# Will this change to a Trainium2 kernel pass its check?

The kernel runs 3 model parts in a row (siglip, confl, internlm) on the 8 cores of one Trainium2 chip. It is written with Tile and Bass and kept as a source tree under src/, which a build step joins into one file. The check builds it, runs it in the instruction-level simulator with the race detector on, and compares the outputs with a reference. The source before the change passes.

## The change

~~~diff
--- a/src/common/attention.py
+++ b/src/common/attention.py
@@ -4,20 +4,21 @@
 ACT = mybir.ActivationFunctionType
 AX = mybir.AxisListType
 COMBOS = 8
-PV = ((2, 3), (4, 7))
+SCORES = (0, 1, 3)
+PV = ((2, 2), (4, 7))
 def score(nc, a, s, n, i, q, k):
-    if n + i > 1:
-        nc.tensor.wait_ge(s.at_e, n + i - 1)
-    nc.tensor.matmul(a.f32(i % 2), q(i % 2, i // 2), k(i % 2), start=True, stop=True).then_inc(s.at_s, 1)
+    if n + i > 2:
+        nc.tensor.wait_ge(s.at_e, n + i - 2)
+    nc.tensor.matmul(a.f32(SCORES[i % 3]), q(i % 2, i // 2), k(i % 2), start=True, stop=True).then_inc(s.at_s, 1)
 def peak(nc, a, s, n, i):
     nc.vector.wait_ge(s.at_s, n + i + 1)
-    nc.vector.tensor_reduce(a["sm"][:, i % 4, 0:1], a.f32(i % 2), AX.X, ALU.max, negate=True).then_inc(s.at_m, 1)
+    nc.vector.tensor_reduce(a["sm"][:, i % 4, 0:1], a.f32(SCORES[i % 3]), AX.X, ALU.max, negate=True).then_inc(s.at_m, 1)
 def power(nc, a, s, n, i):
     sm = a["sm"][:, i % 4, :]
     nc.scalar.wait_ge(s.at_m, n + i + 1)
     if n + i > 2:
         nc.scalar.wait_ge(s.at_t, n + i - 2)
-    nc.scalar.activation(a["P"][:, i % 3, :], a.f32(i % 2), ACT.Exp, bias=sm[:, 0:1], accum_out=sm[:, 1:2]).then_inc(s.at_e, 1)
+    nc.scalar.activation(a["P"][:, i % 3, :], a.f32(SCORES[i % 3]), ACT.Exp, bias=sm[:, 0:1], accum_out=sm[:, 1:2]).then_inc(s.at_e, 1)
 def scale(nc, a, s, n, i):
     sm = a["sm"][:, i % 4, :]
     nc.vector.wait_ge(s.at_e, n + i + 1)
@@ -40,8 +41,8 @@
         nc.scalar.wait_ge(s.at_v, n + i - 1)
     nc.scalar.copy(a["PT"][:, i % 2, :], a.f32(5 + i % 2)).then_inc(s.at_c, 1)
 def region(a, i, dh, rows):
-    lo = rows * (i % 2)
-    return a.bank[PV[i // 4][i % 2]][lo : lo + dh, 0:256]
+    lo, col = rows * (i % 2), 0 if rows or i // 4 else 256 * (i % 2)
+    return a.bank[PV[i // 4][i % 2]][lo : lo + dh, col : col + 256]
 def weigh(nc, a, s, n, i, v, dh, rows):
     nc.tensor.wait_ge(s.at_c, n + i + 1)
     c0 = (i // 2 % 2) * 128
@@ -56,19 +57,21 @@
     score(nc, a, s, n, 0, q, k)
     peak(nc, a, s, n, 0)
     power(nc, a, s, n, 0)
-    score(nc, a, s, n, 1, q, k)
-    peak(nc, a, s, n, 1)
+    for i in (1, 2):
+        score(nc, a, s, n, i, q, k)
+        peak(nc, a, s, n, i)
     warm(nc, a, idle, PV[0][0])
     for i in range(COMBOS + 2):
         if i + 1 < COMBOS:
             power(nc, a, s, n, i + 1)
         if i < COMBOS:
             scale(nc, a, s, n, i)
-        if i in (5, 6):
-            out(nc, a, s, n, i - 3, mix, bias, dh, rows)
-        if i + 2 < COMBOS:
-            score(nc, a, s, n, i + 2, q, k)
-            peak(nc, a, s, n, i + 2)
+        if i == 6:
+            for j in (2, 3):
+                out(nc, a, s, n, j, mix, bias, dh, rows)
+        if i + 3 < COMBOS:
+            score(nc, a, s, n, i + 3, q, k)
+            peak(nc, a, s, n, i + 3)
         if 0 < i <= COMBOS:
             keep(nc, a, s, n, i - 1)
         if i > 1:
--- a/src/confl/attn.py
+++ b/src/confl/attn.py
@@ -3,6 +3,7 @@
 from src.confl.config import D, DH, W
 def run(nc, a, s, stream, n, outs, pieces, k0):
     nc.tensor.wait_ge(s.rot_dve, 7)
+    nc.tensor.wait_ge(s.rot_act, 4)
     rows = lambda hd: slice(64 * hd, 64 * hd + 64)
     q = lambda hd, t: a["qT"][:, hd, t * 128 : t * 128 + 128]
     k = lambda hd: a["kT"][:, 0, :]
@@ -10,8 +11,8 @@
     mix = lambda hd, h: a["mixT"][rows(hd), 0, h * 256 : h * 256 + 256]
     out = lambda h: project(nc, a, s, stream, h, outs, tuple(x + 2 * h * y for x, y in zip(pieces, (2, 1, 1))))
     half0 = out(0)
-    rest = lambda: (nc.tensor.wait_ge(s.rot_dve, 8), nc.tensor.wait_ge(s.rot_act, 4))
-    attention.run(nc, a, s, n, q, k, v, mix, lambda hd: 0.0, DH, 64, 5, {1: [rest], 8: half0[0:2], 9: half0[2:4]})
+    rest = lambda: nc.tensor.wait_ge(s.rot_dve, 8)
+    attention.run(nc, a, s, n, q, k, v, mix, lambda hd: 0.0, DH, 64, 5, {0: [rest], 8: half0[0:2], 9: half0[2:4]})
     own.seed(nc, a, s, 0, k0, W)
     mlp.down(out(1), {})
     own.seed(nc, a, s, 1, k0, W)
~~~

## Review

The diff changes score buffering in src/common/attention.py from two PSUM banks to three and moves the PV regions. This look reads lines 1-80 of that file: which waits guard each score bank, each PV region and each tile, and who increments the semaphores?

~~~text
$ cat -n src/common/attention.py | sed -n '1,80p'
1	from concourse import mybir
2	from src.common.warm import warm
3	ALU = mybir.AluOpType
4	ACT = mybir.ActivationFunctionType
5	AX = mybir.AxisListType
6	COMBOS = 8
7	PV = ((2, 3), (4, 7))
8	def score(nc, a, s, n, i, q, k):
9	    if n + i > 1:
10	        nc.tensor.wait_ge(s.at_e, n + i - 1)
11	    nc.tensor.matmul(a.f32(i % 2), q(i % 2, i // 2), k(i % 2), start=True, stop=True).then_inc(s.at_s, 1)
12	def peak(nc, a, s, n, i):
13	    nc.vector.wait_ge(s.at_s, n + i + 1)
14	    nc.vector.tensor_reduce(a["sm"][:, i % 4, 0:1], a.f32(i % 2), AX.X, ALU.max, negate=True).then_inc(s.at_m, 1)
15	def power(nc, a, s, n, i):
16	    sm = a["sm"][:, i % 4, :]
17	    nc.scalar.wait_ge(s.at_m, n + i + 1)
18	    if n + i > 2:
19	        nc.scalar.wait_ge(s.at_t, n + i - 2)
20	    nc.scalar.activation(a["P"][:, i % 3, :], a.f32(i % 2), ACT.Exp, bias=sm[:, 0:1], accum_out=sm[:, 1:2]).then_inc(s.at_e, 1)
21	def scale(nc, a, s, n, i):
22	    sm = a["sm"][:, i % 4, :]
23	    nc.vector.wait_ge(s.at_e, n + i + 1)
24	    nc.vector.reciprocal(sm[:, 2:3], sm[:, 1:2]).then_inc(s.at_r, 1)
25	    nc.gpsimd.wait_ge(s.at_r, n + i + 1)
26	    if n + i > 2:
27	        nc.gpsimd.wait_ge(s.at_t, n + i - 2)
28	    nc.gpsimd.tensor_scalar(a["inverse"][:, i % 3, :], a["ident"][:, :], sm[:, 2:3], None, ALU.mult).then_inc(s.at_p, 1)
29	def turn(nc, a, s, n, i):
30	    t, P, ps = nc.tensor, a["P"][:, i % 3, :], a.f32(5 + i % 2)
31	    t.wait_ge(s.at_p, n + i + 1)
32	    if n + i > 1:
33	        t.wait_ge(s.at_c, n + i - 1)
34	    for c in range(4):
35	        x = t.matmul(ps[:, c * 128 : c * 128 + 128], P[:, c * 128 : c * 128 + 128], a["inverse"][:, i % 3, :], start=True, stop=True, skip_group_check=True)
36	    x.then_inc(s.at_t, 1)
37	def keep(nc, a, s, n, i):
38	    nc.scalar.wait_ge(s.at_t, n + i + 1)
39	    if n + i > 1:
40	        nc.scalar.wait_ge(s.at_v, n + i - 1)
41	    nc.scalar.copy(a["PT"][:, i % 2, :], a.f32(5 + i % 2)).then_inc(s.at_c, 1)
42	def region(a, i, dh, rows):
43	    lo = rows * (i % 2)
44	    return a.bank[PV[i // 4][i % 2]][lo : lo + dh, 0:256]
45	def weigh(nc, a, s, n, i, v, dh, rows):
46	    nc.tensor.wait_ge(s.at_c, n + i + 1)
47	    c0 = (i // 2 % 2) * 128
48	    po = region(a, i, dh, rows)[:, c0 : c0 + 128]
49	    for c in range(4):
50	        x = nc.tensor.matmul(po, v(c, i % 2), a["PT"][:, i % 2, c * 128 : c * 128 + 128], start=c == 0, stop=c == 3, skip_group_check=True)
51	    x.then_inc(s.at_v, 1)
52	def out(nc, a, s, n, i, mix, bias, dh, rows):
53	    nc.vector.wait_ge(s.at_v, n + i + 1)
54	    nc.vector.tensor_scalar(mix(i % 2, i // 4), region(a, i, dh, rows), bias(i % 2), None, ALU.add).then_inc(s.at_x, 1)
55	def run(nc, a, s, n, q, k, v, mix, bias, dh, rows, idle, between):
56	    score(nc, a, s, n, 0, q, k)
57	    peak(nc, a, s, n, 0)
58	    power(nc, a, s, n, 0)
59	    score(nc, a, s, n, 1, q, k)
60	    peak(nc, a, s, n, 1)
61	    warm(nc, a, idle, PV[0][0])
62	    for i in range(COMBOS + 2):
63	        if i + 1 < COMBOS:
64	            power(nc, a, s, n, i + 1)
65	        if i < COMBOS:
66	            scale(nc, a, s, n, i)
67	        if i in (5, 6):
68	            out(nc, a, s, n, i - 3, mix, bias, dh, rows)
69	        if i + 2 < COMBOS:
70	            score(nc, a, s, n, i + 2, q, k)
71	            peak(nc, a, s, n, i + 2)
72	        if 0 < i <= COMBOS:
73	            keep(nc, a, s, n, i - 1)
74	        if i > 1:
75	            weigh(nc, a, s, n, i - 2, v, dh, rows)
76	            if i > COMBOS - 1:
77	                out(nc, a, s, n, i - 2, mix, bias, dh, rows)
78	        if i < COMBOS:
79	            turn(nc, a, s, n, i)
80	        for step in between.get(i, ()):
~~~

Lines 1-80 show that callers may differ in rows and dh; under the diff bank 3 turns from PV to scores, and head 1's first-half PV moves to bank 2. The diff calls attention.run from src/confl/attn.py. This look asks who else calls it or its helpers, and where the at_ semaphores and rot_act are named elsewhere in src.

~~~text
$ grep -rnE 'attention\.|import attention|rot_act|rot_dve|at_[esmtrpcvx]\b' src
src/common/attention.py:10:        nc.tensor.wait_ge(s.at_e, n + i - 1)
src/common/attention.py:11:    nc.tensor.matmul(a.f32(i % 2), q(i % 2, i // 2), k(i % 2), start=True, stop=True).then_inc(s.at_s, 1)
src/common/attention.py:13:    nc.vector.wait_ge(s.at_s, n + i + 1)
src/common/attention.py:14:    nc.vector.tensor_reduce(a["sm"][:, i % 4, 0:1], a.f32(i % 2), AX.X, ALU.max, negate=True).then_inc(s.at_m, 1)
src/common/attention.py:17:    nc.scalar.wait_ge(s.at_m, n + i + 1)
src/common/attention.py:19:        nc.scalar.wait_ge(s.at_t, n + i - 2)
src/common/attention.py:20:    nc.scalar.activation(a["P"][:, i % 3, :], a.f32(i % 2), ACT.Exp, bias=sm[:, 0:1], accum_out=sm[:, 1:2]).then_inc(s.at_e, 1)
src/common/attention.py:23:    nc.vector.wait_ge(s.at_e, n + i + 1)
src/common/attention.py:24:    nc.vector.reciprocal(sm[:, 2:3], sm[:, 1:2]).then_inc(s.at_r, 1)
src/common/attention.py:25:    nc.gpsimd.wait_ge(s.at_r, n + i + 1)
src/common/attention.py:27:        nc.gpsimd.wait_ge(s.at_t, n + i - 2)
src/common/attention.py:28:    nc.gpsimd.tensor_scalar(a["inverse"][:, i % 3, :], a["ident"][:, :], sm[:, 2:3], None, ALU.mult).then_inc(s.at_p, 1)
src/common/attention.py:31:    t.wait_ge(s.at_p, n + i + 1)
src/common/attention.py:33:        t.wait_ge(s.at_c, n + i - 1)
src/common/attention.py:36:    x.then_inc(s.at_t, 1)
src/common/attention.py:38:    nc.scalar.wait_ge(s.at_t, n + i + 1)
src/common/attention.py:40:        nc.scalar.wait_ge(s.at_v, n + i - 1)
src/common/attention.py:41:    nc.scalar.copy(a["PT"][:, i % 2, :], a.f32(5 + i % 2)).then_inc(s.at_c, 1)
src/common/attention.py:46:    nc.tensor.wait_ge(s.at_c, n + i + 1)
src/common/attention.py:51:    x.then_inc(s.at_v, 1)
src/common/attention.py:53:    nc.vector.wait_ge(s.at_v, n + i + 1)
src/common/attention.py:54:    nc.vector.tensor_scalar(mix(i % 2, i // 4), region(a, i, dh, rows), bias(i % 2), None, ALU.add).then_inc(s.at_x, 1)
src/common/sems.py:1:LOCAL = """zero up_pe up_act dn_pe dn_act dn_dve at_s at_m at_e at_r at_p at_t
src/common/sems.py:2:at_c at_v at_x con_pool con_dve col_act fin fin1 fin2 fin3 res_in
src/common/sems.py:4:v_act v_dve res_pe res_act vec_in cst_dve vec_pe vec_dve rot_pe rot_dve
src/common/sems.py:5:rot_act tab_pe tab_dve norm_in row_in glu_pe glu_act glu_dve cv_pe cv_dve cv_tr
src/confl/attn.py:1:from src.common import attention, mlp, own
src/confl/attn.py:5:    nc.tensor.wait_ge(s.rot_dve, 7)
src/confl/attn.py:13:    rest = lambda: (nc.tensor.wait_ge(s.rot_dve, 8), nc.tensor.wait_ge(s.rot_act, 4))
src/confl/attn.py:14:    attention.run(nc, a, s, n, q, k, v, mix, lambda hd: 0.0, DH, 64, 5, {1: [rest], 8: half0[0:2], 9: half0[2:4]})
src/confl/attn.py:21:    return mlp.steps(nc, a, s, h, pieces, D, lhs, [128], a["cw_o"], [(s.at_x, outs + 2 * h + 2)], stream.at(plan.WO), (1, 3))
src/confl/qkv.py:15:        t.wait_ge(s.rot_dve, 2)
src/confl/qkv.py:23:            h and t.wait_ge(s.rot_act, 1)
src/confl/qkv.py:31:            v.tensor_scalar(raw[:, cols], a.f32(ACC[i], 256), vec("b_k" if i else "b_q"), 1.0 if i else SCALE, ALU.add, ALU.mult).then_inc(s.rot_dve, 1)
src/confl/qkv.py:34:            nc.scalar.activation(a["vraw"][:, h, :], a.f32(ACC[2], 256), ACT.Identity, bias=vec("b_v")).then_inc(s.rot_act, 1)
src/confl/qkv.py:38:        t.wait_ge(s.rot_dve, 4 * h + i + 1)
src/confl/qkv.py:40:    t.wait_ge(s.rot_act, 2 * h + 1)
src/confl/qkv.py:45:    nc.vector.wait_ge(s.at_s, 8)
src/confl/qkv.py:58:            v.tensor_tensor(dst[:, 0, cols], raw[:, cols], t1, ALU.add).then_inc(s.rot_dve, 1)
src/confl/qkv.py:61:            v.tensor_tensor(dst[64:128, 1, cols], raw[64:128, cols], t1[64:128, :], ALU.add).then_inc(s.rot_dve, 1)
(44 lines in all)
~~~

The same lines 1-80 place tiles with a.f32 and a.bank, of whose users elsewhere only src/confl/qkv.py:31 and 34 have been printed. This look asks which lines in src touch banks through those two names or through numbered PSUM banks, so that bank 3 and bank 2 can be followed before and after attention.

~~~text
$ grep -rnE '\.f32\(|\.bank\b|\.bank\[|psum|PSUM' src
src/prologue.py:23:    ps, loaded = a.f32(7, vs.w), (s.vec_in, 16 * len(vs.loads))
src/prologue.py:63:        ps = a.f32(i, vec.w)
src/schedule.py:29:        vectors.keep(nc, a.f32(7, vs.w), a["vecS"][:, 0 : vs.w], (s.vec_pe, 2), s.vec_dve)
src/internlm/mix.py:6:    t, ps = nc.tensor, a.f32(7, 256)
src/internlm/mix.py:26:            x = t.matmul(a.f32(bank), a["mixI"][:, g * 128 : g * 128 + 128], a["iw_o"][:, g, cols], start=g == 0, stop=g == 1)
src/internlm/mix.py:30:        (eng.tensor_copy if n % 2 else eng.copy)(part[:, cols], a.f32(bank)).then_inc(sem, 1)
src/internlm/mix.py:39:    t, ps, recv, y2 = nc.tensor, a.f32(6, 256), flat(a["recv1"]), a["y2"]
src/internlm/spread.py:14:    nc.tensor.matmul(a.f32(BANK, 1), a["gsum"][:, :], a["mv"][:, 1, 0:1], start=True, stop=True).then_inc(s.il_pe, 1)
src/internlm/spread.py:18:    v.tensor_scalar(tot[:, 1:2], a.f32(BANK, 1), -1.0 / 256, -EPS, ALU.mult, ALU.add)
src/internlm/scores.py:8:    t, ps = nc.tensor, a.f32(2, 256)
src/internlm/scores.py:27:        x = t.transpose(a.f32(3, 256)[:, g * 128 : g * 128 + 128], a["sT"][:, g * 128 : g * 128 + 128], a["ident32"][:, :])
src/internlm/scores.py:31:    return a.bank[1][:, 256:258]
src/internlm/scores.py:33:    v, sc = a.f32(3, 256).rearrange("p (g s) -> p g s", g=2), nc.scalar
src/internlm/qkv.py:26:        return t.matmul(a.bank[bank][:, lo : lo + B], a["iw_qkv"][:, c, m * B : m * B + B], tokens.tile(a["hall1"], c, 1), start=start, stop=stop)
src/internlm/qkv.py:33:    nc.scalar.copy(a["vT"][:, :], a.f32(7, B)).then_inc(s.il_act, 1)
src/internlm/qkv.py:47:    turn(nc, a, by_group(a.f32(0, 2 * B)), by_group(a["it1"][:, :]), q).then_inc(s.il_dve, 1)
src/internlm/qkv.py:49:    turn(nc, a, a.f32(1, B), a["it2"][:, 0:B], a["rot"][:, :])
src/common/warm.py:4:        nc.tensor.matmul(a.f32(bank), a["ident"][:, :], zeros, start=True, stop=True, skip_group_check=True)
src/common/arena.py:12:        self.bank = [nc.alloc_psum_tensor(f"bank{i}", [128, 512], F32) for i in range(BANKS)]
src/common/arena.py:21:        return [self.t[n][(slice(None),) * len(self.t[n].shape)] for n in names] + [self.bank[b][:, :] for b in banks]
src/common/arena.py:25:        return self.bank[i][:, 0:n]
src/common/arena.py:27:        return self.bank[i][:, :].bitcast(BF16)[:, 0:n]
src/common/mlp.py:6:    place = lambda m: a.f32((n + m) % 2, 256)[0 : sizes[m], :]
src/common/mlp.py:39:        ps, on_dve = a.f32(2 + q % 2, cols), q in dve
src/common/own.py:11:    return a.f32(BANK + h, W) if k in DIRECT[h] else a["xown"][:, h, 0:W]
src/common/own.py:15:    return a.bank[BANK + h][:, 500:502]
src/common/own.py:17:    t, ps, direct = nc.tensor, a.f32(BANK + h, W), k in DIRECT[h]
src/common/own.py:24:    t, ps, recv, sel = nc.tensor, a.f32(BANK + h, W), a[f"recv{h}"], ones(a, h, k)[0]
src/common/own.py:35:        v.scalar_tensor_tensor(x, a.f32(BANK + h, W), factor, x, ALU.mult, ALU.add)
src/common/attention.py:11:    nc.tensor.matmul(a.f32(i % 2), q(i % 2, i // 2), k(i % 2), start=True, stop=True).then_inc(s.at_s, 1)
src/common/attention.py:14:    nc.vector.tensor_reduce(a["sm"][:, i % 4, 0:1], a.f32(i % 2), AX.X, ALU.max, negate=True).then_inc(s.at_m, 1)
src/common/attention.py:20:    nc.scalar.activation(a["P"][:, i % 3, :], a.f32(i % 2), ACT.Exp, bias=sm[:, 0:1], accum_out=sm[:, 1:2]).then_inc(s.at_e, 1)
src/common/attention.py:30:    t, P, ps = nc.tensor, a["P"][:, i % 3, :], a.f32(5 + i % 2)
src/common/attention.py:41:    nc.scalar.copy(a["PT"][:, i % 2, :], a.f32(5 + i % 2)).then_inc(s.at_c, 1)
src/common/attention.py:44:    return a.bank[PV[i // 4][i % 2]][lo : lo + dh, 0:256]
src/confl/chain.py:9:    v, t, x, y, ps = nc.vector, nc.tensor, a["xown"][:, h, :], a[f"y0_{h}"], a.f32(own.BANK + h, Ws)
src/confl/conv.py:17:        return lambda c, start, stop: t.matmul(a.f32(GLU[h][i], 256), w[:, i, c, :], tokens.half(hall, c), start=start, stop=stop)
src/confl/conv.py:21:    nc.scalar.activation(a["sig"][:, h, :], a.f32(GLU[h][1], 256), ACT.Sigmoid, bias=vec("b_gate")).then_inc(s.glu_act, 1)
src/confl/conv.py:24:    nc.vector.scalar_tensor_tensor(a["uT"][:, 7 + 256 * h : 263 + 256 * h], a.f32(GLU[h][0], 256), vec("b_u"), a["sig"][:, h, :], ALU.add, ALU.mult).then_inc(s.glu_dve, 1)
src/confl/conv.py:30:            x = p.matmul(a.f32(CV[t], 128), a["uT"][:, t * 128 + j : t * 128 + j + 128], a["diag"][:, j, :], start=j == 0, stop=j == TAPS - 1)
(53 lines in all)
~~~

The first grep gave confl/attn.py:14 as a caller and cut the last four of 44 lines; the second showed mlp.py:6 and 39 placing tiles in banks 0 to 3. This look reads the confl caller: which rows, q, k and between steps does it pass, and what precedes and follows them?

~~~text
$ cat -n src/confl/attn.py | sed -n '1,24p'
1	from src.common import attention, mlp, own
2	from src.confl import chain, plan
3	from src.confl.config import D, DH, W
4	def run(nc, a, s, stream, n, outs, pieces, k0):
5	    nc.tensor.wait_ge(s.rot_dve, 7)
6	    rows = lambda hd: slice(64 * hd, 64 * hd + 64)
7	    q = lambda hd, t: a["qT"][:, hd, t * 128 : t * 128 + 128]
8	    k = lambda hd: a["kT"][:, 0, :]
9	    v = lambda c, hd: a["V"][:, c, hd * DH : hd * DH + DH]
10	    mix = lambda hd, h: a["mixT"][rows(hd), 0, h * 256 : h * 256 + 256]
11	    out = lambda h: project(nc, a, s, stream, h, outs, tuple(x + 2 * h * y for x, y in zip(pieces, (2, 1, 1))))
12	    half0 = out(0)
13	    rest = lambda: (nc.tensor.wait_ge(s.rot_dve, 8), nc.tensor.wait_ge(s.rot_act, 4))
14	    attention.run(nc, a, s, n, q, k, v, mix, lambda hd: 0.0, DH, 64, 5, {1: [rest], 8: half0[0:2], 9: half0[2:4]})
15	    own.seed(nc, a, s, 0, k0, W)
16	    mlp.down(out(1), {})
17	    own.seed(nc, a, s, 1, k0, W)
18	    chain.collect(nc, a, s, 0, k0, 1.0, True)
19	def project(nc, a, s, stream, h, outs, pieces):
20	    lhs = lambda m, u: a["mixT"][:, 0, h * 256 + u * 128 : h * 256 + u * 128 + 128]
21	    return mlp.steps(nc, a, s, h, pieces, D, lhs, [128], a["cw_o"], [(s.at_x, outs + 2 * h + 2)], stream.at(plan.WO), (1, 3))
~~~

The first grep showed that qkv.py:45 waits for at_s at 8, inside confl, and that rot_act and rot_dve are incremented at qkv.py:31, 34, 58 and 61. This look reads src/confl/qkv.py: does the earlier wait for rot_act 4 come after its producers, and which banks do they use?

~~~text
$ cat -n src/confl/qkv.py | sed -n '1,70p'
1	from concourse import mybir
2	from src.common import exchange, tokens
3	from src.confl import plan
4	from src.confl.config import K, SCALE
5	ALU = mybir.AluOpType
6	ACT = mybir.ActivationFunctionType
7	ACC, SWAP, VT = (0, 1, 4), (7, 2), 3
8	ORDER = ((0, 1), (1, 0))
9	def project(nc, a, s, stream, h, arrived, copies, vec, hooks={}):
10	    t, v, hall, w = nc.tensor, nc.vector, a[f"hall{h}"], a["cw_qkv"]
11	    cols = slice(h * 256, h * 256 + 256)
12	    for i in range(3):
13	        t.wait_ge(*stream.at(plan.WQ + i))
14	    if h:
15	        t.wait_ge(s.rot_dve, 2)
16	    def acc(i):
17	        return lambda c, start, stop: t.matmul(a.f32(ACC[i], 256), w[:, i, c, :], tokens.half(hall, c), start=start, stop=stop)
18	    both = exchange.chunks(nc, s, h, K, arrived, (acc(0), acc(1)))
19	    for i in range(3):
20	        if i < 2:
21	            x = next(both)
22	        else:
23	            h and t.wait_ge(s.rot_act, 1)
24	            for c in range(K):
25	                x = acc(i)(c, c == 0, c == K - 1)
26	        x.then_inc(s.rot_pe, 1)
27	        hooks.get(i, lambda: None)()
28	        if i < 2:
29	            v.wait_ge(s.rot_pe, 6 * h + i + 1)
30	            raw = a["qraw"] if i == 0 else a["kraw"]
31	            v.tensor_scalar(raw[:, cols], a.f32(ACC[i], 256), vec("b_k" if i else "b_q"), 1.0 if i else SCALE, ALU.add, ALU.mult).then_inc(s.rot_dve, 1)
32	        else:
33	            nc.scalar.wait_ge(s.rot_pe, 6 * h + 3)
34	            nc.scalar.activation(a["vraw"][:, h, :], a.f32(ACC[2], 256), ACT.Identity, bias=vec("b_v")).then_inc(s.rot_act, 1)
35	    t.wait_ge(s.dn_act, copies[0])
36	    t.wait_ge(s.dn_dve, copies[1])
37	    for i in ORDER[h]:
38	        t.wait_ge(s.rot_dve, 4 * h + i + 1)
39	        t.matmul(a.f32(SWAP[i], 256), a["swap"][:, :], (a["qraw"], a["kraw"])[i][:, cols], start=True, stop=True).then_inc(s.rot_pe, 1)
40	    t.wait_ge(s.rot_act, 2 * h + 1)
41	    for u in range(2):
42	        x = t.transpose(a.b16(VT, 256)[:, u * 128 : u * 128 + 128], a["vraw"][:, h, u * 128 : u * 128 + 128], a["ident"][:, :])
43	    x.then_inc(s.rot_pe, 1)
44	def clear(nc, a, s):
45	    nc.vector.wait_ge(s.at_s, 8)
46	    nc.vector.memset(a["qT"][64:128, 0, :], 0.0)
47	    nc.vector.memset(a["qT"][0:64, 1, :], 0.0)
48	def rotate(nc, a, s, h):
49	    v, cols = nc.vector, slice(h * 256, h * 256 + 256)
50	    for n, i in enumerate(ORDER[h]):
51	        raw, dst = ((a["qraw"], a["qT"]), (a["kraw"], a["kT"]))[i]
52	        t1 = a["rt"][:, i, :]
53	        v.wait_ge(s.rot_pe, 6 * h + 4 + n)
54	        v.tensor_tensor(t1, a.f32(SWAP[i], 256), a["sinT"][:, cols], ALU.mult)
55	        v.tensor_tensor(raw[:, cols], raw[:, cols], a["cosT"][:, cols], ALU.mult)
56	        v.drain()
57	        if i:
58	            v.tensor_tensor(dst[:, 0, cols], raw[:, cols], t1, ALU.add).then_inc(s.rot_dve, 1)
59	        else:
60	            v.tensor_tensor(dst[0:64, 0, cols], raw[0:64, cols], t1[0:64, :], ALU.add)
61	            v.tensor_tensor(dst[64:128, 1, cols], raw[64:128, cols], t1[64:128, :], ALU.add).then_inc(s.rot_dve, 1)
62	    nc.scalar.wait_ge(s.rot_pe, 6 * h + 6)
63	    nc.scalar.copy(a["V"][:, 2 * h : 2 * h + 2, 0:128], a.b16(VT, 256).rearrange("p (u e) -> p u e", u=2)).then_inc(s.rot_act, 1)
~~~

The cut list of callers left the rest of src unseen, and attention.run takes dh, rows and bias as arguments. This look asks which lines under src/siglip, a folder that the cut list did not reach, call attention or use its banks or semaphores.

~~~text
$ grep -rnE 'attention|rot_|at_[esmtrpcvx]|f32\(|bank|attn' src/siglip
src/siglip/attn.py:1:from src.common import attention, exchange, mlp
src/siglip/attn.py:18:    attention.run(nc, a, s, 0, q, k, v, mix, lambda hd: a["qkvb"][0:DH, 4 + hd : 5 + hd], DH, 0, 5, {8: half0[0:4], 9: half0[4:7]})
src/siglip/attn.py:23:    ready = [(s.at_x, 2 * h + 1), (s.at_x, 2 * h + 2)]
src/siglip/qkv.py:14:    t, w, ps, bias = nc.tensor, a["sw_qkv"], a.f32(FOLD[part], 6), a["biasA"]
src/siglip/qkv.py:38:    nc.vector.tensor_tensor(a["qkvb"][0:DH, part], a.f32(FOLD[2 * v], 6)[0:DH, part], cols[0:DH, part], ALU.add).then_inc(s.fold_dve, 1)
src/siglip/qkv.py:48:        ps = a.f32(BANKS[g])[0:DH, h * 256 : h * 256 + 256]
src/siglip/qkv.py:58:        ps, b = a.f32(BANKS[g])[0:DH, :], a["qkvb"][0:DH, g : g + 1]
src/siglip/qkv.py:71:        ps = a.f32((u + 2) % 4, QKV)
src/siglip/entry.py:47:        ps, r = a.f32(h, W), slice(32 * h, 32 * h + 32)
~~~

The siglip grep gave attention.run at src/siglip/attn.py:18 with n 0 and rows 0, and src/siglip/qkv.py:71 places tiles in banks (u + 2) % 4. Under the diff score 2 takes bank 3 without any at_e wait at n 0. What orders PE after the readers of bank 3 before line 18?

~~~text
$ cat -n src/siglip/attn.py | sed -n '1,40p'
1	from src.common import attention, exchange, mlp
2	from src.siglip import chain, plan
3	from src.siglip.config import D, DH
4	def run(nc, a, s, stream):
5	    q = lambda hd, t: a["qT"][:, hd, t * 128 : t * 128 + 128]
6	    k = lambda hd: a["kT"][:, hd, :]
7	    v = lambda c, hd: a["V"][:, c, hd * DH : hd * DH + DH]
8	    mix = lambda hd, h: a["mixT"][0:DH, hd, h * 256 : h * 256 + 256]
9	    for sem in (s.qk_dve, s.qk_act, s.v_act, s.v_dve):
10	        nc.tensor.wait_ge(sem, 2)
11	    for load in (plan.BO, plan.BD):
12	        nc.tensor.wait_ge(*stream.at(load))
13	    nc.vector.wait_ge(s.norm_in, 128)
14	    nc.gpsimd.wait_ge(s.v_pe, 4)
15	    exchange.credit(nc, s, s.free, *(a[n][:] for n in ("recv0", "recv1", "hall0", "hall1")))
16	    half0 = project(nc, a, s, stream, 0)
17	    half0.insert(0, lambda: nc.gpsimd.wait_ge(s.free, exchange.ARRIVE))
18	    attention.run(nc, a, s, 0, q, k, v, mix, lambda hd: a["qkvb"][0:DH, 4 + hd : 5 + hd], DH, 0, 5, {8: half0[0:4], 9: half0[4:7]})
19	    mlp.down(project(nc, a, s, stream, 1), {})
20	    chain.collect(nc, a, s, 0)
21	def project(nc, a, s, stream, h):
22	    lhs = lambda m, u: a["mixT"][:, m, h * 256 + u * 128 : h * 256 + u * 128 + 128]
23	    ready = [(s.at_x, 2 * h + 1), (s.at_x, 2 * h + 2)]
24	    return mlp.steps(nc, a, s, h, (6 * h, 2 * h, 4 * h), D, lhs, [128, 128], a["sw_o"], ready, stream.at(plan.WO), (1, 2, 4, 5))
~~~

The siglip grep also placed BANKS, FOLD and (u + 2) % 4 tiles in src/siglip/qkv.py at lines 14 to 71. Hazards so far are bank 3 overwritten early by score 2, bank 2 read while written, and waits that block. Which engine reads each of these banks, and which semaphore does it increment?

~~~text
$ cat -n src/siglip/qkv.py | sed -n '1,80p'
1	from concourse import mybir
2	from src.siglip import plan
3	from src.siglip.config import DH, HEADS, K, QKV, SCALE
4	ALU = mybir.AluOpType
5	ACT = mybir.ActivationFunctionType
6	BANKS = (4, 7, 5, 6)
7	def clear(nc, a, s):
8	    nc.gpsimd.wait_ge(s.vec_pe, 2)
9	    for n in ("sw_o", "qT", "kT", "mixT"):
10	        x = nc.gpsimd.memset(a[n][64:128, :, :], 0.0)
11	    x.then_inc(s.zero, 1)
12	FOLD = (6, 6, 2)
13	def fold(nc, a, s, stream, part):
14	    t, w, ps, bias = nc.tensor, a["sw_qkv"], a.f32(FOLD[part], 6), a["biasA"]
15	    t.wait_ge(s.col_act, 1)
16	    t.wait_ge(*stream.at(plan.WQ + part))
17	    if part == 2:
18	        t.wait_ge(s.n1_evd, 3)
19	    for hd in range(HEADS):
20	        out = ps[0:DH, 2 * part + hd : 2 * part + hd + 1]
21	        for c in range(K):
22	            x = t.matmul(out, w[:, part, c, hd * DH : hd * DH + DH], bias[:, c : c + 1], start=c == 0, stop=c == K - 1, skip_group_check=True)
23	    part and x.then_inc(s.fold_pe, 1)
24	def scale(nc, a, s, stream, i):
25	    nc.vector.wait_ge(s.col_act, 1)
26	    nc.vector.wait_ge(*stream.at(plan.WQ + i))
27	    gain = a["gainA"][:, :].unsqueeze(2).broadcast_to([128, K, QKV])
28	    nc.vector.tensor_tensor(a["sg_qkv"][:, i, :, :], a["sw_qkv"][:, i, :, :], gain, ALU.mult).then_inc(s.fold_w, 1)
29	def scale_k(nc, a, s, stream):
30	    nc.scalar.wait_ge(s.col_act, 1)
31	    nc.scalar.wait_ge(*stream.at(plan.WK))
32	    for c in range(K):
33	        x = nc.scalar.activation(a["sg_qkv"][:, 1, c, :], a["sw_qkv"][:, 1, c, :], ACT.Copy, scale=a["gainA"][:, c : c + 1])
34	    x.then_inc(s.fold_k, 1)
35	def biases(nc, a, s, cols, v):
36	    part = slice(4, 6) if v else slice(0, 4)
37	    nc.vector.wait_ge(s.fold_pe, 1 + v)
38	    nc.vector.tensor_tensor(a["qkvb"][0:DH, part], a.f32(FOLD[2 * v], 6)[0:DH, part], cols[0:DH, part], ALU.add).then_inc(s.fold_dve, 1)
39	def keys(nc, a, s, h):
40	    t, h1, w = nc.tensor, a["h1"], a["sg_qkv"]
41	    t.wait_ge(s.n1_act, 2 * h + 2)
42	    t.wait_ge(s.n1_evd, 2 * h + 2)
43	    for g in range(4):
44	        i, hd = g // 2, g % 2
45	        t.wait_ge(*((s.fold_w, 1), (s.fold_k, 1))[i])
46	        if g == 3 and h == 0:
47	            t.wait_ge(s.fold_dve, 1)
48	        ps = a.f32(BANKS[g])[0:DH, h * 256 : h * 256 + 256]
49	        for c in range(K):
50	            x = t.matmul(ps, w[:, i, c, hd * DH : hd * DH + DH], h1[:, c, h * 256 : h * 256 + 256], start=c == 0, stop=c == K - 1, skip_group_check=True)
51	        x.then_inc(s.qk_pe, 1)
52	def keep(nc, a, s):
53	    nc.vector.wait_ge(s.fold_dve, 1)
54	    for eng in (nc.vector, nc.scalar, nc.tensor):
55	        eng.wait_ge(s.zero, 1)
56	    for g in range(4):
57	        i, hd = g // 2, g % 2
58	        ps, b = a.f32(BANKS[g])[0:DH, :], a["qkvb"][0:DH, g : g + 1]
59	        if i:
60	            nc.scalar.wait_ge(s.fold_dve, 1)
61	            nc.scalar.wait_ge(s.qk_pe, 5 + g)
62	            nc.scalar.activation(a["kT"][0:DH, hd, :], ps, ACT.Identity, bias=b).then_inc(s.qk_act, 1)
63	        else:
64	            nc.vector.wait_ge(s.qk_pe, 5 + g)
65	            nc.vector.tensor_scalar(a["qT"][0:DH, hd, :], ps, b, SCALE, ALU.add, ALU.mult).then_inc(s.qk_dve, 1)
66	def values(nc, a, s):
67	    t, h1, w = nc.tensor, a["h1"], a["sg_qkv"]
68	    t.wait_ge(s.fold_w, 2)
69	    t.wait_ge(s.fold_dve, 2)
70	    for u in range(4):
71	        ps = a.f32((u + 2) % 4, QKV)
72	        if u == 2:
73	            t.wait_ge(s.res_act, 2)
74	        for c in range(K):
75	            x = t.matmul(ps, h1[:, c, u * 128 : u * 128 + 128], w[:, 2, c, :], start=c == 0, stop=c == K - 1)
76	        x.then_inc(s.v_pe, 1)
77	        eng, sem = ((nc.scalar, s.v_act), (nc.vector, s.v_dve))[u % 2]
78	        eng.wait_ge(s.v_pe, u + 1)
79	        (eng.tensor_copy if u % 2 else eng.copy)(a["V"][:, u, 0:QKV], ps).then_inc(sem, 1)
~~~

The diff puts both heads' first-half PV regions into bank 2, where lines 46-54 let the DVE read for out 2 wait for at_v at n+3 while weigh 3 may write the same bank. Which pages in docs speak of a PSUM bank that is read and written at once?

~~~text
$ grep -rnE 'same bank|bank collision|PSUM bank|psum bank|zero region|2 ?KB|concurrent.*bank|bank.*concurrent' docs
(library or docs, not printed)
~~~

The docs grep pointed to memories/02-psum.md and programming-models/02-tile.md: a TensorE write and a DVE read or write on one bank and partition quadrant at once collide. In siglip, values lines 70-79 with attn.py lines 9-10 close bank 3. Does a race detector under lib/concourse work on PSUM banks and quadrants, or on exact bytes?

~~~text
$ grep -rnE '(collision|PSUM_COLL|quadrant|same[- _]bank|bank_conflict|psum_bank|race_detect|RaceDetect|race detector|class .*Race)' lib/concourse
(library or docs, not printed)
~~~

The grep pointed to lib/concourse/race_detector.pyi, lines 41 to 54, so the detector does know bank and quadrant conflicts. In siglip, rows 0 puts weigh 3 and out 2 in bank 2 from partition 0. Which exact accesses does PsumBankConflict cover, and what ordering does it require?

~~~text
$ cat -n lib/concourse/race_detector.pyi | sed -n '38,58p'
(library or docs, not printed)
~~~

The PSUM grep showed that arena.py:12 allocates the bank tensors itself. Which lines in src open Tile contexts or raw bodies, and how do arena tensors enter them?

~~~text
$ grep -rnE 'tile_critical|critical|tc\.|TileContext|raw|custom|body|Arena\(|\.refs\(|\.aps\(|reads=|writes=' src
src/schedule.py:159:    nc = tc.nc
src/schedule.py:161:    a = Arena(nc, plan.SLAB)
src/schedule.py:170:    with tc.tile_critical(name="layers", done=done):
src/internlm/keys.py:5:    raw, turned = out.rearrange("p b e -> p (b e)"), out.rearrange("p b (q r) -> p b q r", q=plan.KQ)
src/internlm/keys.py:13:            x = t.transpose(ps[:, r * 128 : r * 128 + 128], raw[:, lo : lo + 128], a["ident"][:, :])
src/common/stream.py:4:        self.ring = [tc.alloc_semaphore(f"load{i}") for i in range(RING)]
src/common/plan.py:36:                ("swap", BF, 128, 128), ("diag", BF, 128, 15, 128), ("uT", BF, 128, 526), ("qraw", BF, 128, 512), ("kraw", BF, 128, 512),
src/common/plan.py:37:                ("vraw", BF, 128, 2, 256), ("rt", F, 128, 2, 256), ("sig", F, 128, 2, 256), ("cst", F, 128, 4, 6), ("cmv", F, 128, 4, 2),
src/common/sems.py:13:            setattr(self, n, tc.alloc_semaphore(n))
src/common/sems.py:15:            setattr(self, n, [tc.alloc_semaphore(f"{n}{h}") for h in range(2)])
src/common/sems.py:17:            setattr(self, n, tc.alloc_semaphore(n, fresh=True))
src/confl/qkv.py:30:            raw = a["qraw"] if i == 0 else a["kraw"]
src/confl/qkv.py:31:            v.tensor_scalar(raw[:, cols], a.f32(ACC[i], 256), vec("b_k" if i else "b_q"), 1.0 if i else SCALE, ALU.add, ALU.mult).then_inc(s.rot_dve, 1)
src/confl/qkv.py:34:            nc.scalar.activation(a["vraw"][:, h, :], a.f32(ACC[2], 256), ACT.Identity, bias=vec("b_v")).then_inc(s.rot_act, 1)
src/confl/qkv.py:39:        t.matmul(a.f32(SWAP[i], 256), a["swap"][:, :], (a["qraw"], a["kraw"])[i][:, cols], start=True, stop=True).then_inc(s.rot_pe, 1)
src/confl/qkv.py:42:        x = t.transpose(a.b16(VT, 256)[:, u * 128 : u * 128 + 128], a["vraw"][:, h, u * 128 : u * 128 + 128], a["ident"][:, :])
src/confl/qkv.py:51:        raw, dst = ((a["qraw"], a["qT"]), (a["kraw"], a["kT"]))[i]
src/confl/qkv.py:55:        v.tensor_tensor(raw[:, cols], raw[:, cols], a["cosT"][:, cols], ALU.mult)
src/confl/qkv.py:58:            v.tensor_tensor(dst[:, 0, cols], raw[:, cols], t1, ALU.add).then_inc(s.rot_dve, 1)
src/confl/qkv.py:60:            v.tensor_tensor(dst[0:64, 0, cols], raw[0:64, cols], t1[0:64, :], ALU.add)
src/confl/qkv.py:61:            v.tensor_tensor(dst[64:128, 1, cols], raw[64:128, cols], t1[64:128, :], ALU.add).then_inc(s.rot_dve, 1)
src/build.py:52:            if ours and (n not in self.tree.body or getattr(n, "level", 0)):
src/build.py:67:        self.own = bound(n for n in self.tree.body if n not in self.drop)
src/build.py:120:            body = n.body if isinstance(n.body, list) else [n.body]
src/build.py:121:            mine = bound(body) | {x.arg for x in args}
src/build.py:124:            for x in body:
src/build.py:129:            for x in n.body:
src/build.py:130:                self.visit(x, [*scopes, frozenset(bound(n.body))], top)
src/build.py:171:        for n in m.tree.body:
~~~

race_detector.pyi lines 44-49 answer that two engines in one bank and quadrant without ordering conflict, also when one only reads and whether or not their bytes overlap. The src grep shows tile_critical at schedule.py:170 but not how arena tensors enter it, so hand-written waits likely do the ordering. Still open: later users of banks 0 to 3 in mlp.py. Does the check report the siglip pair out 2 and weigh 3?

## Verdict

1. The change gives scores banks 0, 1 and 3, puts both heads' first-half PV in bank 2, and issues out 2 and out 3 together at i == 6.
2. Bank 3, siglip: values (qkv.py:70-79) reads it on DVE at u 1; siglip/attn.py:9-10 waits for v_dve 2. Closed for that reader. Confl: the V copy at confl/qkv.py:63 brings rot_act to 4, which PE now awaits before score 0. Closed.
3. Scores: score i waits, when n+i > 2, for at_e n+i-2, the Exp of score i-3. score 4 is issued at i 1, after rest at i 0. sm slot 0 is reused by peak 4 after at_e n+2. Closed.
4. Bank 2, confl: rows 64 keeps the heads in different quadrants. Closed.
5. Bank 2, siglip: rows 0 (attn.py:18) puts both heads at partition 0, columns 0 and 256. Before, weigh 3 wrote bank 3 while out 2 read bank 2. Now out 2 waits for at_v 3 alone, which weigh 2 gives; weigh 3 writes the same bank and quadrant. The at_e 7 wait in scale 6 reaches nothing later on PE than turn 3 (at_t 4), and peak 7 reaches score 7, all ahead of weigh 3 on PE. Nothing orders the pair.
6. PsumBankConflict ignores byte overlap, so this weighs most and likely fires as a data race. Later bank users in mlp.steps were not read and stay open.

Forecast: data race.

## The check

~~~text
tile_stack_siglip_confl_internlm.py: 41 modules, 1532 lines
E   concourse.bass_interp.WorkerRaceCondition: Worker process crashed during simulation: 1 (exit code 1), 2 (exit code 1), 3 (exit code 1), 4 (exit code 1), 5 (exit code 1), 6 (exit code 1), 7 (exit code 1), 8 (exit code 1)
E   Worker 1 raised bass_rust.PsumBankConflict: PSUM bank conflict (core 0): DVE READ(bank2) and the earlier PE WRITE(bank2) both use PSUM bank 2, partitions 0-31, and nothing orders them: the earlier instruction is PE instruction #285 and engine DVE is only synchronized with PE instructions through #277. Two engines may not access one 2048-byte PSUM bank within the same 32-partition quadrant at the same time, reads included and whether or not their bytes overlap (here partitions 0-71 on PE and 0-71 on DVE): the bank is one single-ported RAM per partition and the hardware does not arbitrate. On trn2 the NEFF runs to completion and NRT reports TRAINIUM_NC_ERROR_TYPE_PSUM_COLLISION (NRT_EXEC_COMPLETED_WITH_ERR, code 1004), a colliding read can return corrupted data and a colliding Activation or DVE write is mostly dropped; measured for every pairing of a PE write, an Activation read or write and a DVE read or write in one block, clean across quadrants and across banks. Order the two with a semaphore wait, or put them on different banks. (neuron-cc's scheduler fences such pairs, in a pa
E   Prior Instruction I-945 :  PE Matmult out=[dt.float32@bank2_set+384:[[512, 72], [1, 128]]] in=[dt.bfloat16@timed_kernel/PT_150_set+896:[[1024, 128], [1, 128]], dt.bfloat16@timed_kernel/V_148_set+504:[[576, 128], [1, 72]]] start_tensor_calc=False stop_tensor_calc=True tile_size=(128, 128) tile_position=(0, 0)  update:S[at_v]++1 layer=timed_kernel
E   Current Instruction I-961 : DVE TensorScalarPtr wait:S[at_v]>=3 out=[dt.bfloat16@timed_kernel/mixT_151_set:[[1024, 72], [1, 256]]] in=[dt.float32@bank2_set:[[512, 72], [1, 256]], dt.float32@timed_kernel/qkvb_109_set+4:[[6, 72], [1, 1]]] op0=AluOpType.add reverse0=False op1=AluOpType.bypass reverse1=False apply_transpose=False is_tensor_scalar_addr=False is_scalar_tensor_tensor=False is_tensor_tensor_scan=False negate_second_output=False  update:S[at_x]++1 layer=timed_kernel
E   Prior WRITE AP: PhysicalAccessPattern(ap=[[512, 72], [1, 128]], offset=384, dtype=dt.float32, dynamic_ap_info=None, memref='bank2', memsetref='bank2_set', shape_register=None, bass_ap=None)
E   Current READ AP: PhysicalAccessPattern(ap=[[512, 72], [1, 256]], offset=0, dtype=dt.float32, dynamic_ap_info=None, memref='bank2', memsetref='bank2_set', shape_register=None, bass_ap=None)
E   Prior Instruction Traceback:
E     File "test_sim_stack_siglip_confl_internlm.py", line 1161, in test_tile_stack_siglip_confl_internlm
E       _rtest()
E     File "test_sim_stack_siglip_confl_internlm.py", line 867, in test_tile_stack_siglip_confl_internlm
E       _ret = tile_stack_siglip_confl_internlm_kernel(tc, ins, outs)
E     File "src/main.py:6, in tile_stack_siglip_confl_internlm_kernel
E       schedule__run(tc, ins, outs)
E     File "src/schedule.py:173, in schedule__run
E       schedule__blocks(nc, a, s, stream, vs, vc, vt, full)
E     File "src/schedule.py:33, in schedule__blocks
E       siglip_attn__run(nc, a, s, stream)
E     File "src/siglip/attn.py:18, in siglip_attn__run
E       common_attention__run(nc, a, s, 0, q, k, v, mix, lambda hd: a["qkvb"][0:siglip_config__DH, 4 + hd : 5 + hd], siglip_config__DH, 0, 5, {8: half0[0:4], 9: half0[4:7]})
E     File "src/common/attention.py:78, in common_attention__run
E       common_attention__weigh(nc, a, s, n, i - 2, v, dh, rows)
E     File "src/common/attention.py:51, in common_attention__weigh
E       x = nc.tensor.matmul(po, v(c, i % 2), a["PT"][:, i % 2, c * 128 : c * 128 + 128], start=c == 0, stop=c == 3, skip_group_check=True)
E   Current Instruction Traceback:
E     File "test_sim_stack_siglip_confl_internlm.py", line 1161, in test_tile_stack_siglip_confl_internlm
E       _rtest()
E     File "test_sim_stack_siglip_confl_internlm.py", line 867, in test_tile_stack_siglip_confl_internlm
E       _ret = tile_stack_siglip_confl_internlm_kernel(tc, ins, outs)
E     File "src/main.py:6, in tile_stack_siglip_confl_internlm_kernel
E       schedule__run(tc, ins, outs)
E     File "src/schedule.py:173, in schedule__run
E       schedule__blocks(nc, a, s, stream, vs, vc, vt, full)
E     File "src/schedule.py:33, in schedule__blocks
E       siglip_attn__run(nc, a, s, stream)
E     File "src/siglip/attn.py:18, in siglip_attn__run
E       common_attention__run(nc, a, s, 0, q, k, v, mix, lambda hd: a["qkvb"][0:siglip_config__DH, 4 + hd : 5 + hd], siglip_config__DH, 0, 5, {8: half0[0:4], 9: half0[4:7]})
E     File "src/common/attention.py:71, in common_attention__run
E       common_attention__out(nc, a, s, n, j, mix, bias, dh, rows)
E     File "src/common/attention.py:55, in common_attention__out
E       nc.vector.tensor_scalar(mix(i % 2, i // 4), common_attention__region(a, i, dh, rows), bias(i % 2), None, common_attention__ALU.add).then_inc(s.at_x, 1)
E   (The other workers' errors are in this exception's `raised`, and on stderr.)
1 failed
~~~

## Finding the cause

The check answered yes: out 2 on DVE at attention.py:71 reads bank 2 unordered with weigh 3 on PE, in siglip. This look reads the changed run function, to place a wait: what stands between weigh 3 and the out pair on PE and DVE, and can such a wait block?

~~~text
$ cat -n src/common/attention.py | sed -n '43,86p'
43	def region(a, i, dh, rows):
44	    lo, col = rows * (i % 2), 0 if rows or i // 4 else 256 * (i % 2)
45	    return a.bank[PV[i // 4][i % 2]][lo : lo + dh, col : col + 256]
46	def weigh(nc, a, s, n, i, v, dh, rows):
47	    nc.tensor.wait_ge(s.at_c, n + i + 1)
48	    c0 = (i // 2 % 2) * 128
49	    po = region(a, i, dh, rows)[:, c0 : c0 + 128]
50	    for c in range(4):
51	        x = nc.tensor.matmul(po, v(c, i % 2), a["PT"][:, i % 2, c * 128 : c * 128 + 128], start=c == 0, stop=c == 3, skip_group_check=True)
52	    x.then_inc(s.at_v, 1)
53	def out(nc, a, s, n, i, mix, bias, dh, rows):
54	    nc.vector.wait_ge(s.at_v, n + i + 1)
55	    nc.vector.tensor_scalar(mix(i % 2, i // 4), region(a, i, dh, rows), bias(i % 2), None, ALU.add).then_inc(s.at_x, 1)
56	def run(nc, a, s, n, q, k, v, mix, bias, dh, rows, idle, between):
57	    score(nc, a, s, n, 0, q, k)
58	    peak(nc, a, s, n, 0)
59	    power(nc, a, s, n, 0)
60	    for i in (1, 2):
61	        score(nc, a, s, n, i, q, k)
62	        peak(nc, a, s, n, i)
63	    warm(nc, a, idle, PV[0][0])
64	    for i in range(COMBOS + 2):
65	        if i + 1 < COMBOS:
66	            power(nc, a, s, n, i + 1)
67	        if i < COMBOS:
68	            scale(nc, a, s, n, i)
69	        if i == 6:
70	            for j in (2, 3):
71	                out(nc, a, s, n, j, mix, bias, dh, rows)
72	        if i + 3 < COMBOS:
73	            score(nc, a, s, n, i + 3, q, k)
74	            peak(nc, a, s, n, i + 3)
75	        if 0 < i <= COMBOS:
76	            keep(nc, a, s, n, i - 1)
77	        if i > 1:
78	            weigh(nc, a, s, n, i - 2, v, dh, rows)
79	            if i > COMBOS - 1:
80	                out(nc, a, s, n, i - 2, mix, bias, dh, rows)
81	        if i < COMBOS:
82	            turn(nc, a, s, n, i)
83	        for step in between.get(i, ()):
84	            step()
~~~

The trace left one point open, the later users of banks 0 to 3 in src/common/mlp.py, seen at lines 6 and 39 by grep. This look reads them: which banks do the half-0 project steps and down write, and on which waits, after out 3 now reads bank 2?

~~~text
$ cat -n src/common/mlp.py | sed -n '1,60p'
1	from concourse import mybir
2	from src.common import exchange, tokens
3	ACT = mybir.ActivationFunctionType
4	def up(nc, a, s, h, n, K, w, sizes, func, bias, arrived, loaded, hooks):
5	    t, hall, hid = nc.tensor, a[f"hall{h}"], a[f"hid{h}"]
6	    place = lambda m: a.f32((n + m) % 2, 256)[0 : sizes[m], :]
7	    def tile(m):
8	        return lambda c, start, stop: t.matmul(place(m), w(c, m), tokens.half(hall, c), start=start, stop=stop)
9	    def free(m):
10	        if n + m > 1:
11	            t.wait_ge(s.up_act, n + m - 1)
12	    t.wait_ge(*loaded)
13	    free(0)
14	    free(1)
15	    both = exchange.chunks(nc, s, h, K, arrived, (tile(0), tile(1)))
16	    for m, rows in enumerate(sizes):
17	        if m < 2:
18	            i = next(both)
19	        else:
20	            free(m)
21	            for c in range(K):
22	                i = tile(m)(c, c == 0, c == K - 1)
23	        i.then_inc(s.up_pe, 1)
24	        nc.scalar.wait_ge(s.up_pe, n + m + 1)
25	        nc.scalar.activation(hid[0:rows, m, :], place(m), func, bias=bias(m)[0:rows, 0:1]).then_inc(s.up_act, 1)
26	        hooks.get(m, lambda: None)()
27	def pieces(D):
28	    return [(u, lo, min(512, D - lo)) for u in range(2) for lo in range(0, D, 512)]
29	def steps(nc, a, s, h, n, D, lhs, sizes, w, ready, loaded, dve=(), later=None):
30	    t, part, count = nc.tensor, a[f"part{h}"], len(pieces(D)) // 2
31	    def copied(q):
32	        mine = sum(p in dve for p in range(q))
33	        return n[1] + q - mine, n[2] + mine
34	    def step(q, u, lo, cols):
35	        if q == 0:
36	            t.wait_ge(*loaded)
37	            t.wait_ge(s.dn_act, n[1])
38	            t.wait_ge(s.dn_dve, n[2])
39	        ps, on_dve = a.f32(2 + q % 2, cols), q in dve
40	        if q > 1:
41	            before = copied(q - 1)
42	            t.wait_ge(*((s.dn_dve, before[1]) if q - 2 in dve else (s.dn_act, before[0])))
43	        for m, rows in enumerate(sizes):
44	            if q == 0 or (u == 1 and lo == 0):
45	                t.wait_ge(*ready[m] if q == 0 else ready[-1])
46	            i = t.matmul(ps, lhs(m, u), w[0:rows, m, lo : lo + cols], start=m == 0, stop=m == len(sizes) - 1)
47	        i.then_inc(s.dn_pe, 1)
48	        eng = nc.vector if on_dve else nc.scalar
49	        eng.wait_ge(s.dn_pe, n[0] + q + 1)
50	        out = part[:, u, lo : lo + cols]
51	        (eng.tensor_copy(out, ps) if on_dve else eng.copy(out, ps)).then_inc(s.dn_dve if on_dve else s.dn_act, 1)
52	        if q % count == count - 1:
53	            send = lambda: scatter(nc, a, s, h, u, D, copied(q + 1))
54	            send() if later is None else later.append(send)
55	    return [lambda q=q, p=p: step(q, *p) for q, p in enumerate(pieces(D))]
56	def down(todo, hooks):
57	    for q, step in enumerate(todo):
58	        step()
59	        hooks.get(q, lambda: None)()
60	def scatter(nc, a, s, h, u, D, copies):
~~~

The read of attention.py shows weigh 3 at i 5 and the out pair at i 6, with nothing that weigh 3 needs behind the pair on DVE. mlp.py:39 and 45 show that the first siglip step takes bank 2 on at_x 1; PE passes turn 7 first, whose at_p 8 needs the reciprocal behind out 3 on DVE. Does one wait before the pair cure the conflict?

The message names a PsumBankConflict on bank 2, partitions 0-31: DVE at attention.py:71 (out 2, waiting for at_v 3) against PE at line 51, column 384. In siglip, n and rows are 0, so weigh 3 writes columns 384 to 511, the second 128 of head 1's region at 256. The changed PV pair (2, 2) and region at line 44 put head 1 beside head 0 in bank 2; before, it lay in bank 3. out 2 waits for weigh 2 alone, and DVE is synchronized with PE through #277, while the write is #285. The rule ignores byte overlap. Confl's rows 64 keeps the heads in different quadrants. The missing order is at_v n + 4, the count of weigh 3, before the first out of the pair.

~~~diff
--- a/src/common/attention.py
+++ b/src/common/attention.py
@@ -67,6 +67,7 @@
         if i < COMBOS:
             scale(nc, a, s, n, i)
         if i == 6:
+            nc.vector.wait_ge(s.at_v, n + 4)
             for j in (2, 3):
                 out(nc, a, s, n, j, mix, bias, dh, rows)
         if i + 3 < COMBOS:
~~~

The conflict between out 2 and weigh 3 should go, since DVE then waits for at_v n + 4. No deadlock is likely: PE reaches weigh 3 at i 5 without anything behind that wait on DVE. The check likely passes.

~~~text
tile_stack_siglip_confl_internlm.py: 41 modules, 1533 lines
Relative error of output 0 in the simulator: 3.649e-03
Relative error of output 1 in the simulator: 4.975e-03
Relative error of output 2 in the simulator: 6.490e-03
1 passed
~~~

## Why

In src/common/attention.py the change sets first-half PV to (2, 2), and region puts head 1 at column 256 of bank 2 when rows is 0, as at src/siglip/attn.py:18. Out 2 on DVE reads columns 0 to 255 of that bank after at_v 3, weigh 2's count; weigh 3 on PE writes columns 384 to 511, both on partitions 0-71. The check reported PsumBankConflict: nothing orders the pair. With one DVE wait for at_v n + 4, weigh 3's count, added before outs 2 and 3, the check passed.

In these versions, siglip's out 2 and weigh 3 conflicted in one bank on the same partitions when at_v 3 was the highest at_v count awaited before out 2, and held either in separate banks with that count or in one bank with at_v 4 awaited.

Read before the verdict: src/common/attention.py:1-80, src/confl/attn.py:1-24, src/confl/qkv.py:1-70, src/siglip/attn.py:1-40, src/siglip/qkv.py:1-80, lib/concourse/race_detector.pyi:38-58.
